# Will this change to a Trainium2 kernel pass its check?

The kernel runs 3 model parts in a row (electra, cnx2, lstm) on the 8 cores of one Trainium2 chip. It is written with Tile and Bass and kept as a source tree under src/, which a build step joins into one file. The check builds it, runs it in the instruction-level simulator with the race detector on, and compares the outputs with a reference. The source before the change passes.

## The change

~~~diff
--- a/src/cnx2/ffn.py
+++ b/src/cnx2/ffn.py
@@ -4,8 +4,7 @@
 from src.common.pe import zero
 from src.common.views import windows
 Act = mybir.ActivationFunctionType
-UP = ((3, 0), (3, 1), (2, 1))
-DOWN = (((0, 0), (0, 1), (1, 0), (1, 1), (2, 0), (2, 1)), ((3, 0), (3, 1), (0, 0), (0, 1), (1, 0), (1, 1)))
+UP = ((3, 0), (3, 1), (0, 0))
 def up(env, s, b):
     nc, a, pe, act, dve = env.nc, env.arena, s.pe, s.act, s.dve
     s.need(nc.tensor, f"c_wup{b}", "ones", "zeros")
@@ -30,59 +29,45 @@
         pe.hold(nc.scalar, marks[m])
         g = act(nc.scalar.activation(a["c_hid"][:, m, :], ps[m], Act.Gelu_apprx_tanh, bias=a[f"c_bup{b}"][:, m:m + 1]))
         s.give(UP[m], act, g)
-        s.note(f"c_hid{m}", (act, g))
         act.hold(nc.vector, g)
         q = dve(nc.vector.scalar_tensor_tensor(out=a["c_junk"][:, m, :], in0=a["c_hid"][:, m, :], scalar=1.0, in1=a["c_hid"][:, m, :], op0=Op.mult, op1=Op.mult, accum_out=a["c_ssq"][:, m:m + 1]))
     s.note("c_ssq", (dve, q))
+    s.note("c_hid", (act, g))
     s.done(pe, pe.n, "c_hall0", "c_hall1", f"c_wup{b}")
     s.done(act, g, f"c_bup{b}")
     s.done(dve, dve.n, "c_junk", "c_ssq")
-def down(env, s, b, part, mails, hooks):
+def down(env, s, b, mail):
     nc, a, pe, act, dve = env.nc, env.arena, s.pe, s.act, s.dve
-    w, hid, ls = a[f"c_wdown{b}"], a[("c_hid", "c_hidg")[part]], a[f"c_col{b}"][:, COL["ls"]:COL["ls"] + KT]
-    banks, ps, evac = DOWN[part], {}, []
-    def product(k, ms):
-        if k not in ps:
-            ps[k] = s.take(banks[k])
-            if banks[k][0] == 3:
-                for edge in (slice(0, PAD), slice(PAD + POS, 2 * PAD + POS)):
-                    nc.tensor.matmul(ps[k][:, edge], lhsT=a["ones"][:], rhs=a["zeros"][:, 0:PAD], start=True, stop=True)
-        for m in ms:
-            mm = nc.tensor.matmul(ps[k][:, PAD:PAD + POS], lhsT=w[:, m, 128 * k:128 * k + 128], rhs=hid[:, m, :], start=m == 0, stop=m == MT - 1)
-        return mm
-    if part == 0:
-        env.stream.hold(nc.tensor, f"c_wdown{b}")
-        for m in (0, 1):
-            s.need(nc.tensor, f"c_hid{m}")
-            for k in range(KT - 1):
-                product(k, [m])
-        s.need(nc.tensor, "c_hid2")
-    else:
-        s.need(nc.tensor, f"c_hidg{MT - 1}")
+    ps = [s.take((k // 2, k % 2)) for k in range(KT)]
+    w, evac, ls = a[f"c_wdown{b}"], [], a[f"c_col{b}"][:, COL["ls"]:COL["ls"] + KT]
+    env.stream.hold(nc.tensor, f"c_wdown{b}")
+    s.need(nc.tensor, "c_hid_0")
+    for k in range(KT):
+        nc.tensor.matmul(ps[k][:, PAD:PAD + POS], lhsT=w[:, 0, 128 * k:128 * k + 128], rhs=a["c_hid"][:, 0, :], start=True, stop=False)
+    s.need(nc.tensor, "c_hid_1", "c_hid_2")
     for e in (nc.scalar, nc.vector):
-        for mail in mails:
-            mail.sent.hold(e, mail.sent.n)
+        mail[0].sent.hold(e, mail[0].sent.n)
+        mail[1].sent.hold(e, mail[1].sent.n)
     for k in range(KT):
-        mark = pe(product(k, range(MT) if part or k == KT - 1 else [MT - 1]))
+        for m in (1, 2):
+            mm = nc.tensor.matmul(ps[k][:, PAD:PAD + POS], lhsT=w[:, m, 128 * k:128 * k + 128], rhs=a["c_hid"][:, m, :], start=False, stop=m == 2)
+        mark = pe(mm)
         src = windows(ps[k], 0, OWN, 8, WIN)
-        dst = a["c_send"][:, 2 * part + k // HK, :, :].rearrange("p s (k t) -> p s k t", k=HK)[:, :, k % HK, :]
+        dst = a["c_send"][:, k // HK, :, :].rearrange("p s (k t) -> p s k t", k=HK)[:, :, k % HK, :]
         if k % 2 == 0:
             pe.hold(nc.scalar, mark)
             evac.append((act, act(nc.scalar.activation(dst, src, Act.Copy, scale=ls[:, k:k + 1]))))
         else:
             pe.hold(nc.vector, mark)
             evac.append((dve, dve(nc.vector.tensor_scalar_mul(dst, src, ls[:, k:k + 1]))))
-        s.give(banks[k], *evac[k])
-        if k in hooks:
-            hooks[k]()
+        s.give((k // 2, k % 2), *evac[k])
         if k % HK == HK - 1:
             h = k // HK
             for line, m in evac[-2:]:
                 line.hold(nc.gpsimd, m)
-            i = 2 * part + h
-            arrived = mails[h].send(env, a["c_recv"][:, i, :, :], a["c_send"][:, i, :, :].rearrange("p s f -> p (s f)"), "rearrange", "R p (S f) -> S p R f")
-            s.note(f"c_recv{i}", (mails[h].arrived, arrived))
-    s.done(pe, pe.n, f"c_wdown{b}", "c_hid", "c_hidg")
+            arrived = mail[h].send(env, a["c_recv"][:, h, :, :], a["c_send"][:, h, :, :].rearrange("p s f -> p (s f)"), "rearrange", "R p (S f) -> S p R f")
+            s.note(f"c_recv{h}", (mail[h].arrived, arrived))
+    s.done(pe, pe.n, f"c_wdown{b}", "c_hid")
     s.done(act, act.n, "c_send", f"c_col{b}")
     s.done(dve, dve.n, "c_send", f"c_col{b}")
 
--- a/src/cnx2/finish.py
+++ b/src/cnx2/finish.py
@@ -1,6 +1,5 @@
 from concourse.alu_op_type import AluOpType as Op
-from src.cnx2.config import HALO, HK, OWN, PAD, WIN
-from src.common.pe import spin
+from src.cnx2.config import HALO, HK, OWN, WIN
 from src.common.views import spread
 PART = HK * WIN
 def enter(env, s):
@@ -16,42 +15,32 @@
     pool(nc.gpsimd.tensor_scalar(out=x[:, :, 0:HALO], in0=x[:, :, 0:HALO], scalar1=a["edge"][:, 0:1], scalar2=None, op0=Op.mult))
     s.note("c_x'", (pool, pool(nc.gpsimd.tensor_scalar(out=x[:, :, WIN - HALO:], in0=x[:, :, WIN - HALO:], scalar1=a["edge"][:, 1:2], scalar2=None, op0=Op.mult))))
     s.done(pool, pool.n, "c_x", "c_xb", f"c_lsb{b}", "edge")
-def total(env, s, bank, i):
-    a, ps = env.arena, s.take(bank)[:, PAD:PAD + PART]
-    s.need(env.nc.tensor, f"c_recv{i}")
-    for r in range(8):
-        mm = env.nc.tensor.matmul(ps, lhsT=a["ident"][:], rhs=a["c_recv"][:, i, r, :], start=r == 0, stop=r == 7)
-    s.pe.hold(env.nc.vector, s.pe(mm))
-    return ps.rearrange("p (k t) -> p k t", k=HK)
-def add(env, s):
-    dve, x = s.dve, env.arena["c_x"]
-    s.need(env.nc.vector, "c_x'")
+def add(env, s, last):
+    nc, a, dve, x = env.nc, env.arena, s.dve, env.arena["c_x"]
+    s.need(nc.vector, "c_x'")
+    marks, parts = [], []
     for h in range(2):
-        ps, xs = total(env, s, (2, h), h), x[:, HK * h:HK * h + HK, :]
-        m = dve(env.nc.vector.tensor_tensor(out=xs, in0=ps, in1=xs, op=Op.add))
-        s.give((2, h), dve, m)
-        s.note(f"c_x{h}", (dve, m))
-        spin(env, s, (1, 1), 1)
-def add_weighed(env, s, last):
-    nc, a, dve, x, factor = env.nc, env.arena, s.dve, env.arena["c_x"], env.arena["c_den"][:, 1:2]
-    plus = lambda out, ps, xs: dve(nc.vector.scalar_tensor_tensor(out=out, in0=ps, scalar=factor, in1=xs, op0=Op.mult, op1=Op.add))
-    s.need(nc.vector, "c_factor", "c_x0", "c_x1")
-    marks, parts, own = [], [], slice(HALO, HALO + OWN)
-    for h in range(2):
-        ps, xs = total(env, s, (3, h), 2 + h), x[:, HK * h:HK * h + HK, :]
+        bank = s.take((3, h))
+        s.need(nc.tensor, f"c_recv{h}")
+        for r in range(8):
+            mm = nc.tensor.matmul(bank[:, 0:PART], lhsT=a["ident"][:], rhs=a["c_recv"][:, h, r, :], start=r == 0, stop=r == 7)
+        m = s.pe(mm)
+        s.pe.hold(nc.vector, m)
+        ps, xs = bank[:, 0:PART].rearrange("p (k t) -> p k t", k=HK), x[:, HK * h:HK * h + HK, :]
         if last:
-            marks.append(plus(a["c_y1"][:, h, :].rearrange("p (k t) -> p k t", k=HK), ps[:, :, own], xs[:, :, own]))
+            y = a["c_y1"][:, h, :].rearrange("p (k t) -> p k t", k=HK)
+            marks.append(dve(nc.vector.tensor_tensor(out=y, in0=ps[:, :, HALO:HALO + OWN], in1=xs[:, :, HALO:HALO + OWN], op=Op.add)))
             s.give((3, h), dve, marks[h])
             s.note(f"c_y1{h}", (dve, marks[h]))
         else:
-            marks.append(plus(a["c_xb"][:, HK * h:HK * h + HK, :], ps, xs))
+            marks.append(dve(nc.vector.tensor_tensor(out=a["c_xb"][:, HK * h:HK * h + HK, :], in0=ps, in1=xs, op=Op.add)))
             parts.append((ps, xs))
     if not last:
         s.note("c_xb", (dve, marks[1]))
     for h, (ps, xs) in enumerate(parts):
-        m = plus(xs, ps, xs)
+        m = dve(nc.vector.tensor_tensor(out=xs, in0=ps, in1=xs, op=Op.add))
         s.give((3, h), dve, m)
         s.note("c_x", (dve, m))
     s.done(s.pe, s.pe.n, "ident", "c_recv")
-    s.done(dve, dve.n, "c_x", "c_den", "c_y1" if last else "c_xb")
+    s.done(dve, dve.n, "c_x", "c_y1" if last else "c_xb")
 
--- a/src/cnx2/layer.py
+++ b/src/cnx2/layer.py
@@ -2,8 +2,8 @@
 from src.common.exchange import Mail
 from src.common.pe import spin
 def run(env, s, loads):
-    h_mail, a_mail, y_mail = ([Mail(env, f"c_{n}{h}", renew=h == 0 and n != "a") for h in range(2)] for n in "hay")
-    z_mail = Mail(env, "c_z")
+    h_mail, y_mail = ([Mail(env, f"c_{n}{h}", renew=h == 0) for h in range(2)] for n in "hy")
+    z_mail = Mail(env, "c_z", renew=True)
     def load(mail):
         env.stream.issue(s, loads.pop(0), gate=(mail.sent, mail.sent.n))
     s.meet(env.nc.scalar, env.nc.vector)
@@ -20,22 +20,20 @@
         spin(env, s, (1, 0), (7, 9)[b])
         ffn.up(env, s, b)
         response.share(env, s, b, z_mail)
-        ffn.down(env, s, b, 0, a_mail, {1: lambda: response.weigh(env, s)})
-        ffn.down(env, s, b, 1, y_mail, {})
-        spin(env, s, (2, 0), 2)
-        finish.add(env, s)
-        response.factor(env, s)
+        load(z_mail)
+        spin(env, s, (3, 0), (7, 5)[b])
         if b == 0:
-            load(y_mail[0])
             prepare.diagonals(env, s, 1, 5, 7)
-        spin(env, s, (2, 0), 1)
-        finish.add_weighed(env, s, b == 1)
+        response.scale(env, s)
+        ffn.down(env, s, b, y_mail)
+        load(y_mail[0])
+        spin(env, s, (3, 1), 3)
+        finish.add(env, s, b == 1)
     for h in range(2):
         s.need(env.nc.gpsimd, f"c_y1{h}")
         m = h_mail[h].send(env, env.arena["y1all"][:, h, :, :], env.arena["c_y1"][:, h, :], "repeat", "R p f -> S p R f")
         s.note(f"y1all{h}", (h_mail[h].arrived, m))
         h_mail[h].close(s, [f"c_hall{h}", "y1all"], [f"c_h{h}", "c_y1"])
-        for mail in (a_mail[h], y_mail[h]):
-            mail.close(s, ["c_recv"], ["c_send"])
+        y_mail[h].close(s, ["c_recv"], ["c_send"])
     z_mail.close(s, ["c_sizes"], ["c_ssq"])
 
--- a/src/cnx2/plan.py
+++ b/src/cnx2/plan.py
@@ -10,8 +10,8 @@
     ("c_mean", (128, OWN), F32), ("c_std", (128, OWN), F32), ("c_rstd", (128, OWN), F32),
     ("c_h0", (128, HK * OWN), BF16), ("c_h1", (128, HK * OWN), BF16), ("c_hid", (128, MT, POS), BF16), ("c_junk", (128, MT, POS), BF16),
     ("c_ssq", (128, 4), F32), ("c_size", (128, 3), F32), ("c_sizes", (128, 8, 3), F32), ("c_gs", (128, 4), F32), ("c_den", (128, 4), F32),
-    ("c_junk2", (128, 24), F32),
-    ("c_send", (128, 4, 8, HK * WIN), BF16), ("c_recv", (128, 4, 8, HK * WIN), BF16), ("c_hidg", (128, MT, POS), BF16),
+    ("c_scale", (128, 4), F32), ("c_junk2", (128, 24), F32),
+    ("c_send", (128, 2, 8, HK * WIN), BF16), ("c_recv", (128, 2, 8, HK * WIN), BF16),
 ]
 MAIL = [("c_hall0", (128, 8, HK * OWN), BF16), ("c_hall1", (128, 8, HK * OWN), BF16)]
 KEPT = [("c_y1", (128, 2, HK * OWN), BF16), ("y1all", (128, 2, 8, HK * OWN), BF16), ("y1t", (128, KT, POS), BF16)]
--- a/src/cnx2/response.py
+++ b/src/cnx2/response.py
@@ -1,6 +1,6 @@
 from concourse import mybir
 from concourse.alu_op_type import AluOpType as Op
-from src.cnx2.config import COL, GRN_EPS, MT, PAD
+from src.cnx2.config import COL, GRN_EPS, MT
 from src.common import tables
 Act = mybir.ActivationFunctionType
 def share(env, s, b, mail):
@@ -15,25 +15,28 @@
     s.note("c_gs", (s.pool, gs))
     s.done(s.act, m, "c_size", "c_ssq", "tiny")
     s.done(s.pool, gs, "c_gs", "c_size", f"c_col{b}")
-def weigh(env, s):
-    nc, a, dve = env.nc, env.arena, s.dve
-    s.need(nc.vector, "c_gs", "c_hid2")
-    for m in range(MT):
-        s.note(f"c_hidg{m}", (dve, dve(nc.vector.tensor_scalar_mul(a["c_hidg"][:, m, :], a["c_hid"][:, m, :], a["c_gs"][:, m:m + 1]))))
-    s.done(dve, dve.n, "c_hid", "c_gs", "c_hidg")
-def factor(env, s):
+def scale(env, s):
     nc, a, pe, act, dve = env.nc, env.arena, s.pe, s.act, s.dve
-    bank, den = s.take((0, 0))[:, PAD:PAD + 24], a["c_den"]
+    bank, den, sc, hid = s.take((3, 1)), a["c_den"], a["c_scale"], a["c_hid"]
+    dve.hold(nc.tensor, dve.n)
     s.need(nc.scalar, "c_sizes")
     m = act(nc.scalar.activation(a["c_sizes"][:], a["c_sizes"][:], Act.Sqrt, bias=a["tiny"][:]))
     act.hold(nc.tensor, m)
-    m = pe(nc.tensor.matmul(bank, lhsT=a["mean32"][:], rhs=a["c_sizes"][:].rearrange("p r m -> p (r m)"), start=True, stop=True))
+    m = pe(nc.tensor.matmul(bank[:, 0:24], lhsT=a["mean32"][:], rhs=a["c_sizes"][:].rearrange("p r m -> p (r m)"), start=True, stop=True))
     pe.hold(nc.vector, m)
-    m = dve(nc.vector.tensor_scalar(out=a["c_junk2"][:], in0=bank, scalar1=1.0, scalar2=GRN_EPS, op0=Op.mult, op1=Op.add, accum_out=den[:, 0:1]))
-    s.give((0, 0), dve, m)
+    m = dve(nc.vector.tensor_scalar(out=a["c_junk2"][:], in0=bank[:, 0:24], scalar1=1.0, scalar2=GRN_EPS, op0=Op.mult, op1=Op.add, accum_out=den[:, 0:1]))
+    s.give((3, 1), dve, m)
     dve.hold(nc.vector, m)
-    s.note("c_factor", (dve, dve(nc.vector.reciprocal(den[:, 1:2], den[:, 0:1]))))
+    m = dve(nc.vector.reciprocal(den[:, 1:2], den[:, 0:1]))
+    dve.hold(nc.vector, m)
+    s.need(nc.vector, "c_gs", "c_hid")
+    m = dve(nc.vector.tensor_scalar(out=sc[:, 0:MT], in0=a["c_gs"][:, 0:MT], scalar1=den[:, 1:2], scalar2=1.0, op0=Op.mult, op1=Op.add))
+    dve.hold(nc.vector, m)
+    dve.hold(nc.scalar, m)
+    s.note("c_hid_0", (dve, dve(nc.vector.tensor_scalar_mul(hid[:, 0, :], hid[:, 0, :], sc[:, 0:1]))))
+    s.note("c_hid_1", (act, act(nc.scalar.activation(hid[:, 1, :], hid[:, 1, :], Act.Copy, scale=sc[:, 1:2]))))
+    s.note("c_hid_2", (dve, dve(nc.vector.tensor_scalar_mul(hid[:, 2, :], hid[:, 2, :], sc[:, 2:3]))))
     s.done(pe, pe.n, "c_sizes", "mean32")
-    s.done(act, act.n, "c_sizes")
-    s.done(dve, dve.n, "c_junk2", "c_den")
+    s.done(act, act.n, "c_hid", "c_scale", "c_sizes")
+    s.done(dve, dve.n, "c_hid", "c_junk2", "c_den", "c_gs", "c_scale")
 
--- a/src/electra/leave.py
+++ b/src/electra/leave.py
@@ -27,11 +27,15 @@
     s.done(pe, pe.n, "e_nx")
     s.done(act, act.n, "col_a")
     s.done(dve, dve.n, "col_a")
-def share(env, s):
-    a, mail = env.arena, Mail(env, "e_y0")
-    s.need(env.nc.gpsimd, "e_y0")
-    mail.send(env, a["e_y0all"][:], a["e_y0"][:], "repeat", "R p f -> S p R f")
-    mail.close(s, ["e_y0all"], ["e_y0"])
+class Share:
+    def __init__(self, env):
+        self.env, self.mail = env, Mail(env, "e_y0")
+    def quarter(self, s, i):
+        a, cols = self.env.arena, slice(128 * i, 128 * i + 128)
+        s.need(self.env.nc.gpsimd, "e_y0")
+        self.mail.send(self.env, a["e_y0all"][:, :, cols], a["e_y0"][:, cols], "repeat", "R p f -> S p R f")
+        if i == 3:
+            self.mail.close(s, ["e_y0all"], ["e_y0"])
 def store(env):
     nc, a, y = env.nc, env.arena, env.outs[0]
     al = a["e_y0all"]
--- a/src/lstm/layer.py
+++ b/src/lstm/layer.py
@@ -12,36 +12,36 @@
     4: ["0.project"], 5: ["0.flip", "0.share_x"], 6: ["0.scale", "0.up"], 7: ["0.turn", "0.down0"], 8: ["0.down12", "0.share_parts", "1.project"],
     9: ["1.flip", "1.share_x", "0.total", "0.share_out"], 10: ["1.scale", "1.up"], 11: ["1.turn", "1.down0", "2.project"],
 }
-LAST_WAIT = ["2.flip", "2.share_x", "1.down12", "1.share_parts"]
-TAIL = ["3.project", "3.flip", "3.share_x", "2.scale", "2.up", "3.scale", "3.up", "2.turn", "3.turn", "1.total", "1.share_out", "2.down",
-        "2.share_parts", "3.down", "3.share_parts", "2.total", "2.share_out", "3.total", "3.share_out"]
+LAST_WAIT = ["2.flip", "2.share_x"]
+TAIL = ["3.project", "1.down12", "3.flip", "3.share_x", "1.share_parts", "2.scale", "2.up", "3.scale", "3.up", "2.turn", "3.turn", "2.down",
+        "2.share_parts", "3.down", "3.share_parts", "1.total", "1.share_out", "2.total", "2.share_out", "3.total", "3.share_out"]
 RESIDUAL = {1: 0, 2: 1, 7: 2, 9: 3}
+STORES = {5: "e_y0all", 6: "l_y1r"}
 def run(env, s, loads):
     mails = {n: Mail(env, f"l_{n}") for n in ("x0", "x1", "p0", "p1", "p3", "o0", "o1", "o2", "o3")}
     posts = [Post(env, s, g, steps, mails[f"x{g % 2}"], mails[("p0", "p1", "p0", "p3")[g]], mails[f"o{g}"], g == 3) for g, steps in enumerate(TILES)]
-    rec = Recurrence(env, s)
+    rec, y0 = Recurrence(env, s), leave.Share(env)
     tables.warm(env, s, Act.Sigmoid)
     rows.gather(env, s)
     for i in range(STEPS):
-        step(env, s, rec, posts, i)
+        step(env, s, rec, posts, i, y0)
         if loads:
             env.stream.issue(s, loads.pop(0), gate=(s.dve, rec.copied))
-        if i == 10:
-            s.done(s.dve, rec.copied, "l_y1r")
+        if i in STORES:
+            s.done(s.dve, rec.copied, STORES[i])
     assert not loads
     tables.warm(env, s, Act.Sqrt)
     for name in LAST_WAIT:
         stage(posts, name)
     rec.close()
     rec.mails[(STEPS - 1) % 2].arrived.hold(env.nc.tensor, rec.arrived[STEPS])
-    s.done(rec.mails[(STEPS - 1) % 2].arrived, rec.arrived[STEPS], "e_y0all")
     for name in TAIL:
         stage(posts, name)
     return posts
 def stage(posts, name):
     g, what = name.split(".")
     getattr(posts[int(g)], what)()
-def step(env, s, rec, posts, i):
+def step(env, s, rec, posts, i, y0):
     nc = env.nc
     if i == 0:
         env.stream.hold(nc.tensor, "l_bin", "l_win", "l_wback")
@@ -65,8 +65,8 @@
         rec.bias(i + 1)
         rec.gates_x(i + 1, range(0, 8))
     rec.share(i)
-    if i == 7:
-        leave.share(env, s)
+    if i < 4:
+        y0.quarter(s, i)
     if i + 1 < STEPS:
         rec.gates_x(i + 1, range(8, SLOTS))
     if i == 3:
--- a/src/schedule.py
+++ b/src/schedule.py
@@ -27,11 +27,11 @@
         thin = lambda queue, a, b: lloads.w_back(env, queue)[a:b]
         w0, w1 = (cloads.weights(env, b) for b in range(2))
         electra.run(env, s, cloads.small(env, 0),
-                    lambda: w0[0:1] + thin("sp", 0, 18) + w0[1:] + lloads.initial(env),
+                    lambda: w0[0:1] + thin("sp", 0, 18) + lloads.initial(env),
                     lambda i: ((lloads.state(env), cloads.small(env, 1)), (thin("pool", 18, 32),))[i])
         w_in, mlp = lloads.w_in(env), lloads.mlp(env)
         wo, up, md = mlp[0:8], mlp[8:16], mlp[16:19]
-        pauses = [w1[0:1] + w_in[0:2], w1[1:] + w_in[2:5], w_in[5:8], lloads.mlp_small(env) + up[0:3], up[3:6], up[6:8] + wo[0:2], wo[2:8],
+        pauses = [w0[1:] + w1[0:1], w1[1:] + w_in[0:2], w_in[2:6], w_in[6:8] + wo[0:4], wo[4:8] + up[0:4], up[4:8] + lloads.mlp_small(env),
                   md[0:1], md[1:2], md[2:3]]
         cnx2.run(env, s, pauses)
         posts = lstm.run(env, s, pauses)
~~~

## Review

The change rewrites ffn.py, finish.py, response.py, layer.py and the cnx2 plan, and moves load and e_y0 sharing points in schedule.py and lstm/layer.py. Which files does src/ hold?

~~~text
$ wc -l src/*
    1 src/NAME
  206 src/build.py
   10 src/cnx2/config.py
   70 src/cnx2/conv.py
   87 src/cnx2/ffn.py
   56 src/cnx2/finish.py
   40 src/cnx2/layer.py
   10 src/cnx2/loads.py
   17 src/cnx2/plan.py
   26 src/cnx2/prepare.py
   38 src/cnx2/response.py
   27 src/common/arena.py
   23 src/common/columns.py
   27 src/common/constants.py
   17 src/common/env.py
   28 src/common/exchange.py
   15 src/common/fold.py
   45 src/common/lines.py
   17 src/common/map.py
   23 src/common/norm.py
    9 src/common/pe.py
   34 src/common/stream.py
    6 src/common/tables.py
   12 src/common/views.py
   92 src/electra/attend.py
    8 src/electra/config.py
   73 src/electra/ffn.py
   24 src/electra/layer.py
   39 src/electra/leave.py
   30 src/electra/loads.py
   24 src/electra/plan.py
   62 src/electra/qkv.py
   48 src/electra/rows.py
   10 src/lstm/config.py
   86 src/lstm/layer.py
   31 src/lstm/loads.py
   24 src/lstm/plan.py
  205 src/lstm/post.py
   58 src/lstm/prepare.py
   69 src/lstm/recur.py
   35 src/lstm/rows.py
   13 src/main.py
   44 src/schedule.py
 1819 total
~~~

The list shows the common helpers lines.py, exchange.py, arena.py, map.py and stream.py that decide memory, semaphores and queues. How do need, give, take, done, note and meet work in lines.py?

~~~text
$ cat -n src/common/lines.py | sed -n '1,45p'
1	from contextlib import contextmanager
2	class Line:
3	    def __init__(self, tc, name, step=1, fresh=False):
4	        self.sem, self.step, self.n, self.name = tc.alloc_semaphore(name, fresh=fresh), step, 0, name
5	    def __call__(self, inst):
6	        inst.then_inc(self.sem, self.step)
7	        self.n += self.step
8	        return self.n
9	    def hold(self, engine, mark):
10	        engine.wait_ge(self.sem, mark)
11	class Section:
12	    def __init__(self, env, done):
13	        self.env, self.done_at, self.board, self.credit = env, done, {}, {}
14	        self.pe, self.act, self.dve, self.pool = env.lines
15	    def done(self, line, mark, *names):
16	        whole = [self.env.arena[n][:] if isinstance(n, str) else self.env.arena.pair_of(n) for n in names]
17	        self.done_at.setdefault((line.sem, mark), []).extend(whole)
18	    def close_lines(self):
19	        for line in (*self.env.lines, *self.env.transfers):
20	            if line.n:
21	                self.done_at.setdefault((line.sem, line.n), [])
22	    def note(self, name, *marks):
23	        self.board[name] = marks
24	    def need(self, engine, *names):
25	        for name in names:
26	            for line, mark in self.board[name]:
27	                line.hold(engine, mark)
28	    def meet(self, *engines):
29	        for engine in engines:
30	            for line in self.env.lines:
31	                line.hold(engine, line.n)
32	    def give(self, bank, line, mark):
33	        self.credit[bank] = (line, mark)
34	    def take(self, bank):
35	        if bank in self.credit:
36	            line, mark = self.credit.pop(bank)
37	            line.hold(self.env.nc.tensor, mark)
38	        return self.env.arena.banks[bank[0]][:, bank[1], :]
39	@contextmanager
40	def section(env, name):
41	    done = {}
42	    with env.tc.tile_critical(name=name, done=done):
43	        sec = Section(env, done)
44	        yield sec
45	        sec.close_lines()
~~~

lines.py 34-38 show that take waits only on a credit that give left. How does Mail send, renew and close in exchange.py?

~~~text
$ cat -n src/common/exchange.py | sed -n '1,28p'
1	from src.common.lines import Line
2	ARRIVED = 16
3	class Mail:
4	    def __init__(self, env, name, renew=False):
5	        self.name, self.renew, self.outs = name, renew, []
6	        self.arrived = Line(env.tc, f"{name}_in", ARRIVED, fresh=True)
7	        env.transfers.append(self.arrived)
8	        self.own(env)
9	    def own(self, env):
10	        self.sent = Line(env.tc, f"{self.name}_out{len(self.outs) or ''}", env.nc.gpsimd.remote_dma_broadcast_local_sem_inc)
11	        self.outs.append(self.sent)
12	        env.transfers.append(self.sent)
13	    def send(self, env, dst, src, kind, pattern, **sizes):
14	        if self.renew and self.sent.n:
15	            self.own(env)
16	        env.nc.gpsimd.remote_dma_broadcast_einops(dst, src, self.arrived.sem, self.sent.sem, sizes=sizes or None, **{kind: pattern})
17	        self.arrived.n += ARRIVED
18	        self.sent.n += self.sent.step
19	        return self.arrived.n
20	    def close(self, s, dst, src):
21	        s.done(self.arrived, self.arrived.n, *dst)
22	        for sent in self.outs:
23	            s.done(sent, sent.n, *src)
24	def hello(env, s):
25	    a, mail = env.arena, Mail(env, "hello")
26	    s.need(env.nc.gpsimd, "half")
27	    mail.send(env, a["hello"][:].rearrange("p (r f) -> p r f", f=1), a["half"][0:1, 0:1], "repeat", "R p f -> S p R f")
28	    mail.close(s, ["hello"], ["half"])
~~~

exchange.py 14-19 shows one arrived line and, for a mail with renew set, a new sent line at each send after the first. In what order does cnx2 layer.py run these pieces before the change?

~~~text
$ cat -n src/cnx2/layer.py | sed -n '1,40p'
1	from src.cnx2 import conv, ffn, finish, prepare, response
2	from src.common.exchange import Mail
3	from src.common.pe import spin
4	def run(env, s, loads):
5	    h_mail, a_mail, y_mail = ([Mail(env, f"c_{n}{h}", renew=h == 0 and n != "a") for h in range(2)] for n in "hay")
6	    z_mail = Mail(env, "c_z")
7	    def load(mail):
8	        env.stream.issue(s, loads.pop(0), gate=(mail.sent, mail.sent.n))
9	    s.meet(env.nc.scalar, env.nc.vector)
10	    for b in range(2):
11	        conv.norm(env, s, conv.conv(env, s, b, lambda k: k % 4 if b == 0 else k))
12	        conv.share(env, s, h_mail)
13	        if b == 0:
14	            finish.enter(env, s)
15	        finish.residual(env, s, b)
16	        prepare.fold_up(env, s, b)
17	        if b == 0:
18	            prepare.diagonals(env, s, 1, 2, 5)
19	        load(h_mail[0])
20	        spin(env, s, (1, 0), (7, 9)[b])
21	        ffn.up(env, s, b)
22	        response.share(env, s, b, z_mail)
23	        ffn.down(env, s, b, 0, a_mail, {1: lambda: response.weigh(env, s)})
24	        ffn.down(env, s, b, 1, y_mail, {})
25	        spin(env, s, (2, 0), 2)
26	        finish.add(env, s)
27	        response.factor(env, s)
28	        if b == 0:
29	            load(y_mail[0])
30	            prepare.diagonals(env, s, 1, 5, 7)
31	        spin(env, s, (2, 0), 1)
32	        finish.add_weighed(env, s, b == 1)
33	    for h in range(2):
34	        s.need(env.nc.gpsimd, f"c_y1{h}")
35	        m = h_mail[h].send(env, env.arena["y1all"][:, h, :, :], env.arena["c_y1"][:, h, :], "repeat", "R p f -> S p R f")
36	        s.note(f"y1all{h}", (h_mail[h].arrived, m))
37	        h_mail[h].close(s, [f"c_hall{h}", "y1all"], [f"c_h{h}", "c_y1"])
38	        for mail in (a_mail[h], y_mail[h]):
39	            mail.close(s, ["c_recv"], ["c_send"])
40	    z_mail.close(s, ["c_sizes"], ["c_ssq"])
~~~

layer.py 7-29 shows three loads gated on h_mail[0] and y_mail[0]; the change adds a gate on z_mail. How do up and down in ffn.py use banks, waits and marks before the change?

~~~text
$ cat -n src/cnx2/ffn.py | sed -n '1,80p'
1	from concourse import mybir
2	from concourse.alu_op_type import AluOpType as Op
3	from src.cnx2.config import COL, HK, KT, MT, OWN, PAD, POS, WIN
4	from src.common.pe import zero
5	from src.common.views import windows
6	Act = mybir.ActivationFunctionType
7	UP = ((3, 0), (3, 1), (2, 1))
8	DOWN = (((0, 0), (0, 1), (1, 0), (1, 1), (2, 0), (2, 1)), ((3, 0), (3, 1), (0, 0), (0, 1), (1, 0), (1, 1)))
9	def up(env, s, b):
10	    nc, a, pe, act, dve = env.nc, env.arena, s.pe, s.act, s.dve
11	    s.need(nc.tensor, f"c_wup{b}", "ones", "zeros")
12	    for k in range(KT if b == 0 else 0):
13	        zero(env, s.take((k // 2, k % 2)))
14	    ps = [s.take(bank)[:, PAD:PAD + POS] for bank in UP]
15	    hall = [a[f"c_hall{h}"][:].rearrange("p r (k t) -> p r k t", k=HK) for h in range(2)]
16	    def part(m, h):
17	        for i in range(HK):
18	            k = HK * h + i
19	            mm = nc.tensor.matmul(ps[m].rearrange("p (r t) -> p r t", t=OWN), lhsT=a[f"c_wup{b}"][:, k, 128 * m:128 * m + 128],
20	                                  rhs=hall[h][:, :, i, :], start=k == 0, stop=k == KT - 1)
21	        return mm
22	    s.need(nc.tensor, "c_hall0")
23	    part(0, 0)
24	    part(1, 0)
25	    s.need(nc.tensor, "c_hall1")
26	    marks = [pe(part(0, 1)), pe(part(1, 1))]
27	    part(2, 0)
28	    marks.append(pe(part(2, 1)))
29	    for m in range(MT):
30	        pe.hold(nc.scalar, marks[m])
31	        g = act(nc.scalar.activation(a["c_hid"][:, m, :], ps[m], Act.Gelu_apprx_tanh, bias=a[f"c_bup{b}"][:, m:m + 1]))
32	        s.give(UP[m], act, g)
33	        s.note(f"c_hid{m}", (act, g))
34	        act.hold(nc.vector, g)
35	        q = dve(nc.vector.scalar_tensor_tensor(out=a["c_junk"][:, m, :], in0=a["c_hid"][:, m, :], scalar=1.0, in1=a["c_hid"][:, m, :], op0=Op.mult, op1=Op.mult, accum_out=a["c_ssq"][:, m:m + 1]))
36	    s.note("c_ssq", (dve, q))
37	    s.done(pe, pe.n, "c_hall0", "c_hall1", f"c_wup{b}")
38	    s.done(act, g, f"c_bup{b}")
39	    s.done(dve, dve.n, "c_junk", "c_ssq")
40	def down(env, s, b, part, mails, hooks):
41	    nc, a, pe, act, dve = env.nc, env.arena, s.pe, s.act, s.dve
42	    w, hid, ls = a[f"c_wdown{b}"], a[("c_hid", "c_hidg")[part]], a[f"c_col{b}"][:, COL["ls"]:COL["ls"] + KT]
43	    banks, ps, evac = DOWN[part], {}, []
44	    def product(k, ms):
45	        if k not in ps:
46	            ps[k] = s.take(banks[k])
47	            if banks[k][0] == 3:
48	                for edge in (slice(0, PAD), slice(PAD + POS, 2 * PAD + POS)):
49	                    nc.tensor.matmul(ps[k][:, edge], lhsT=a["ones"][:], rhs=a["zeros"][:, 0:PAD], start=True, stop=True)
50	        for m in ms:
51	            mm = nc.tensor.matmul(ps[k][:, PAD:PAD + POS], lhsT=w[:, m, 128 * k:128 * k + 128], rhs=hid[:, m, :], start=m == 0, stop=m == MT - 1)
52	        return mm
53	    if part == 0:
54	        env.stream.hold(nc.tensor, f"c_wdown{b}")
55	        for m in (0, 1):
56	            s.need(nc.tensor, f"c_hid{m}")
57	            for k in range(KT - 1):
58	                product(k, [m])
59	        s.need(nc.tensor, "c_hid2")
60	    else:
61	        s.need(nc.tensor, f"c_hidg{MT - 1}")
62	    for e in (nc.scalar, nc.vector):
63	        for mail in mails:
64	            mail.sent.hold(e, mail.sent.n)
65	    for k in range(KT):
66	        mark = pe(product(k, range(MT) if part or k == KT - 1 else [MT - 1]))
67	        src = windows(ps[k], 0, OWN, 8, WIN)
68	        dst = a["c_send"][:, 2 * part + k // HK, :, :].rearrange("p s (k t) -> p s k t", k=HK)[:, :, k % HK, :]
69	        if k % 2 == 0:
70	            pe.hold(nc.scalar, mark)
71	            evac.append((act, act(nc.scalar.activation(dst, src, Act.Copy, scale=ls[:, k:k + 1]))))
72	        else:
73	            pe.hold(nc.vector, mark)
74	            evac.append((dve, dve(nc.vector.tensor_scalar_mul(dst, src, ls[:, k:k + 1]))))
75	        s.give(banks[k], *evac[k])
76	        if k in hooks:
77	            hooks[k]()
78	        if k % HK == HK - 1:
79	            h = k // HK
80	            for line, m in evac[-2:]:
~~~

ffn.py 12-14 zeroes six banks in layer 0. Which banks and columns do the convolution and norm in conv.py use in each layer, and which waits order them?

~~~text
$ cat -n src/cnx2/conv.py | sed -n '1,70p'
1	from concourse import mybir
2	from concourse.alu_op_type import AluOpType as Op
3	from src.cnx2.config import CH, HK, KT, OWN, PAD, TAPS
4	from src.common import tables
5	from src.common.pe import spin
6	from src.common.views import repeat
7	Act = mybir.ActivationFunctionType
8	HALF = HK * OWN
9	def conv(env, s, b, source):
10	    nc, a, out = env.nc, env.arena, []
11	    s.need(nc.tensor, "c_xb", f"c_diag{b}")
12	    for h in range(2):
13	        ps = s.take((0, h))[:, PAD:PAD + HALF]
14	        for i in range(HK):
15	            for j in range(TAPS):
16	                mm = nc.tensor.matmul(ps[:, OWN * i:OWN * i + OWN], lhsT=a[f"c_diag{b}"][:, KT * j + HK * h + i, :],
17	                                      rhs=a["c_xb"][:, source(HK * h + i), j:j + OWN], start=j == 0, stop=j == TAPS - 1)
18	        out.append(s.pe(mm))
19	    s.done(s.pe, s.pe.n, f"c_diag{b}", "c_xb")
20	    return out
21	def norm(env, s, conved):
22	    nc, a, pe, act, dve = env.nc, env.arena, s.pe, s.act, s.dve
23	    mean, std, rstd = a["c_mean"], a["c_std"], a["c_rstd"]
24	    us = [a.banks[0][:, h, PAD:PAD + HALF].rearrange("p (k t) -> p k t", k=HK) for h in range(2)]
25	    half = lambda name, h: a[name][:, HK * h:HK * h + HK, :]
26	    pe.hold(nc.scalar, conved[0])
27	    copied = [(act, act(nc.scalar.activation(half("c_u", 0), us[0], Act.Copy)))]
28	    pe.hold(nc.vector, conved[1])
29	    copied.append((dve, dve(nc.vector.tensor_copy(out=half("c_u", 1), in_=us[1]))))
30	    spin(env, s, (1, 0), 1)
31	    total = s.take((2, 1))[:, PAD:PAD + OWN]
32	    for h in range(2):
33	        copied[h][0].hold(nc.tensor, copied[h][1])
34	        for k in range(HK * h, HK * h + HK):
35	            mm = nc.tensor.matmul(total, lhsT=a["ones"][:], rhs=a["c_u"][:, k, :], start=k == 0, stop=k == KT - 1)
36	    m = pe(mm)
37	    spin(env, s, (1, 0), 2)
38	    pe.hold(nc.vector, m)
39	    m = dve(nc.vector.tensor_scalar(out=mean[:], in0=total, scalar1=1.0 / CH, scalar2=None, op0=Op.mult))
40	    s.give((2, 1), dve, m)
41	    dve.hold(nc.vector, m)
42	    squares = s.take((2, 0))[:, PAD:PAD + OWN]
43	    act.hold(nc.vector, copied[0][1])
44	    for h in range(2):
45	        m = dve(nc.vector.tensor_tensor(out=half("c_c", h), in0=us[h], in1=repeat(mean[:], HK), op=Op.subtract))
46	        s.give((0, h), dve, m)
47	        dve.hold(nc.scalar, m)
48	        m = act(nc.scalar.activation(half("c_sq", h), half("c_c", h), Act.Square))
49	        act.hold(nc.tensor, m)
50	        for k in range(HK * h, HK * h + HK):
51	            mm = nc.tensor.matmul(squares, lhsT=a["ones"][:], rhs=a["c_sq"][:, k, :], start=k == 0, stop=k == KT - 1)
52	    m = pe(mm)
53	    pe.hold(nc.scalar, m)
54	    m = act(nc.scalar.activation(std[:], squares, Act.Sqrt, scale=1.0 / CH, bias=a["eps6"][:]))
55	    s.give((2, 0), act, m)
56	    act.hold(nc.vector, m)
57	    m = dve(nc.vector.reciprocal(rstd[:], std[:]))
58	    dve.hold(nc.vector, m)
59	    for h in range(2):
60	        out = a[f"c_h{h}"][:].rearrange("p (k t) -> p k t", k=HK)
61	        s.note(f"c_h{h}", (dve, dve(nc.vector.tensor_tensor(out=out, in0=half("c_c", h), in1=repeat(rstd[:], HK), op=Op.mult))))
62	    tables.warm(env, s, Act.Gelu_apprx_tanh)
63	    s.done(pe, pe.n, "c_u", "c_sq")
64	    s.done(act, act.n, "c_u", "c_sq", "c_c", "c_std")
65	    s.done(dve, dve.n, "c_u", "c_mean", "c_c", "c_std", "c_rstd", "c_h0", "c_h1")
66	def share(env, s, mails):
67	    for h in range(2):
68	        s.need(env.nc.gpsimd, f"c_h{h}")
69	        m = mails[h].send(env, env.arena[f"c_hall{h}"][:], env.arena[f"c_h{h}"][:], "repeat", "R p f -> S p R f")
70	        s.note(f"c_hall{h}", (mails[h].arrived, m))
~~~

conv.py 13-42 uses (0, h), (2, 1), (2, 0) and spins whole (1, 0). The hazards are early loads over live tiles, bank pads, reused c_recv, sent renewals and e_y0 quarters. Which order and offsets does map.py give the tiles of the three parts?

~~~text
$ cat -n src/common/map.py | sed -n '1,17p'
1	from src.cnx2 import plan as cnx2
2	from src.common import constants
3	from src.common.arena import TOTAL
4	from src.electra import plan as electra
5	from src.lstm import plan as lstm
6	def place(a):
7	    small = a.stack(0, constants.PLAN + cnx2.CONSTS + cnx2.SHARED + lstm.CONSTS)
8	    weights = a.stack(small, electra.WEIGHTS)
9	    assert a.stack(small, lstm.MLP + lstm.POST_ROWS) <= weights
10	    kept = a.stack(weights, electra.KEPT + cnx2.MAIL + cnx2.KEPT)
11	    state = a.stack(kept, lstm.STATE)
12	    bridge = a.stack(state, electra.CONSTS + electra.BRIDGE)
13	    work = max(a.stack(bridge, electra.FRONT), a.stack(bridge, electra.BACK), a.stack(state, cnx2.WORK))
14	    cweights = a.stack(work, cnx2.WEIGHTS)
15	    assert a.stack(work, lstm.POST) <= cweights
16	    end = a.stack(cweights, lstm.RECUR + lstm.STORED)
17	    assert end <= TOTAL
~~~

map.py 7-16 overlays lstm.MLP and POST_ROWS on electra.WEIGHTS, and POST on cnx2.WEIGHTS; cnx2 WORK lies over electra work memory. Which lstm tiles lie in MLP, POST, STATE, RECUR and STORED?

~~~text
$ cat -n src/lstm/plan.py | sed -n '1,24p'
1	from src.common.arena import BF16, F32
2	from src.lstm.config import BATCH, H, MID, ROWS, SLOTS, STEPS, UNITS, V
3	RECUR = [("l_win", (128, SLOTS, 4, UNITS), BF16), ("l_wback", (128, SLOTS, 4, UNITS), BF16)]
4	MLP = [("l_wmup", (128, SLOTS, MID), BF16), ("l_wmdown", (128, 3, H), BF16), ("l_wo", (128, SLOTS, UNITS), BF16)]
5	CONSTS = [
6	    ("l_bin", (128, 4, UNITS), BF16), ("l_bo", (128, UNITS), BF16), ("l_bmd", (128, UNITS), BF16), ("l_stage", (27, 128), BF16),
7	    ("l_col", (128, 27), F32), ("l_colb", (128, 27), BF16), ("l_bmup", (128, 3), F32),
8	]
9	STATE = [
10	    ("l_h0", (BATCH, H), BF16), ("l_h0p", (BATCH, H), BF16), ("l_c0", (128, V), BF16), ("l_hT", (128, STEPS + 1, SLOTS * BATCH), BF16),
11	    ("l_if", (128, 2, 2 * V), F32), ("l_o", (128, 2, V), F32), ("l_gc", (128, 2 * V), F32), ("l_m", (128, 2 * V), F32), ("l_tc", (128, V), F32),
12	    ("l_h", (128, V), BF16), ("l_hs", (V, 2, 128), BF16),
13	]
14	POST_ROWS = [
15	    ("l_staged", (27, 128), BF16), ("l_y1r", (128, 3, 768), BF16), ("l_tr", (128, SLOTS, ROWS), BF16), ("l_X", (128, 2, SLOTS, ROWS), BF16), ("l_z", (128, 2, MID), BF16), ("l_mean", (128, MID), F32),
16	    ("l_hid", (128, 2, 3, ROWS), BF16), ("l_xT", (UNITS // 2, 2, 2, ROWS), BF16), ("l_xs", (128, 2, UNITS), BF16),
17	]
18	POST = [
19	    ("l_xres", (128, 2, UNITS), F32), ("l_xo", (128, 4, UNITS), F32),
20	    ("l_st", (128, 2, 6), F32), ("l_stall", (128, 2, 8, 6), F32), ("l_mv", (128, 2, 8), F32),
21	    ("l_psend", (128, 2, H), BF16), ("l_precv", (128, 4, 8, UNITS), BF16),
22	    ("l_own", (128, 2, UNITS), BF16), ("l_out2", (128, 8, UNITS), BF16), ("l_out3", (128, 8, UNITS), BF16),
23	]
24	STORED = [(f"l_out{g}", (128, 8, UNITS), BF16) for g in range(2)]
~~~

Early loads: plan.py 4 puts wo and up in MLP. Where do c_w tiles, e_y0, e_y0all, l_y1r and stream.hold occur over src/, and which lines wait on them?

~~~text
$ grep -rnE 'e_y0|l_y1r|stream\.hold|c_wdown|c_wup|cloads|def weights' src
src/electra/layer.py:7:    env.stream.hold(env.nc.sync, "e_wv")
src/electra/rows.py:13:    env.stream.hold(nc.gpsimd, "e_res", "e_vec")
src/electra/rows.py:35:    env.stream.hold(nc.tensor, "e_wo")
src/electra/plan.py:24:KEPT = [("e_y0", (KEEP, D), BF16), ("e_y0all", (KEEP, HEADS, D), BF16)]
src/electra/leave.py:31:    a, mail = env.arena, Mail(env, "e_y0")
src/electra/leave.py:32:    s.need(env.nc.gpsimd, "e_y0")
src/electra/leave.py:33:    mail.send(env, a["e_y0all"][:], a["e_y0"][:], "repeat", "R p f -> S p R f")
src/electra/leave.py:34:    mail.close(s, ["e_y0all"], ["e_y0"])
src/electra/leave.py:37:    al = a["e_y0all"]
src/electra/ffn.py:32:    env.stream.hold(nc.tensor, "e_brow")
src/electra/ffn.py:36:        env.stream.hold(nc.tensor, "e_wup", first=g + 1)
src/electra/ffn.py:56:        env.stream.hold(nc.tensor, "e_wdown", first=half + 1)
src/electra/ffn.py:66:    m = pool(nc.gpsimd.tensor_tensor(out=a["e_y0"][:], in0=a["e_nx"][:], in1=vec[:, 4, :], op=Op.mult))
src/electra/ffn.py:68:    s.note("e_y0", (pool, pool(nc.gpsimd.tensor_tensor(out=a["e_y0"][:], in0=a["e_y0"][:], in1=vec[:, 5, :], op=Op.add))))
src/electra/ffn.py:72:    s.done(pool, pool.n, "e_vec", "e_bias", "e_x1", "e_nx", "e_y0")
src/electra/qkv.py:9:    pe, act, dve, hold = s.pe, s.act, s.dve, env.stream.hold
src/cnx2/ffn.py:11:    s.need(nc.tensor, f"c_wup{b}", "ones", "zeros")
src/cnx2/ffn.py:19:            mm = nc.tensor.matmul(ps[m].rearrange("p (r t) -> p r t", t=OWN), lhsT=a[f"c_wup{b}"][:, k, 128 * m:128 * m + 128],
src/cnx2/ffn.py:37:    s.done(pe, pe.n, "c_hall0", "c_hall1", f"c_wup{b}")
src/cnx2/ffn.py:42:    w, hid, ls = a[f"c_wdown{b}"], a[("c_hid", "c_hidg")[part]], a[f"c_col{b}"][:, COL["ls"]:COL["ls"] + KT]
src/cnx2/ffn.py:54:        env.stream.hold(nc.tensor, f"c_wdown{b}")
src/cnx2/ffn.py:85:    s.done(pe, pe.n, f"c_wdown{b}", "c_hid", "c_hidg")
src/cnx2/prepare.py:19:    nc, a, col, w = env.nc, env.arena, env.arena[f"c_col{b}"], env.arena[f"c_wup{b}"]
src/cnx2/prepare.py:20:    env.stream.hold(nc.tensor, f"c_wup{b}")
src/cnx2/prepare.py:24:    s.note(f"c_wup{b}", (s.dve, m))
src/cnx2/prepare.py:26:    s.done(s.dve, m, f"c_wup{b}", f"c_bup{b}", f"c_col{b}")
src/cnx2/loads.py:7:def weights(env, b):
src/cnx2/loads.py:9:    return [Load(f"c_wup{b}", a[f"c_wup{b}"][:], ins[f"cnx2_w_up{b}"].rearrange("(k p) c -> p k c", p=128)),
src/cnx2/loads.py:10:            Load(f"c_wdown{b}", a[f"c_wdown{b}"][:], ins[f"cnx2_w_down{b}"].rearrange("(m p) c -> p m c", p=128))]
src/schedule.py:2:from src.cnx2 import loads as cloads
src/schedule.py:28:        w0, w1 = (cloads.weights(env, b) for b in range(2))
src/schedule.py:29:        electra.run(env, s, cloads.small(env, 0),
src/schedule.py:31:                    lambda i: ((lloads.state(env), cloads.small(env, 1)), (thin("pool", 18, 32),))[i])
src/common/columns.py:14:        env.stream.hold(nc.tensor, stage)
src/lstm/layer.py:30:            s.done(s.dve, rec.copied, "l_y1r")
src/lstm/layer.py:37:    s.done(rec.mails[(STEPS - 1) % 2].arrived, rec.arrived[STEPS], "e_y0all")
src/lstm/layer.py:47:        env.stream.hold(nc.tensor, "l_bin", "l_win", "l_wback")
src/lstm/rows.py:29:        c = s.act(nc.scalar.activation(a["l_y1r"][:, t, 384 * h:384 * h + 384], ps[:, 0:384], Act.Copy))
src/lstm/rows.py:31:    s.note(f"l_y1r{t}", (s.act, c))
src/lstm/rows.py:33:    s.done(s.act, c, "l_y1r")
(52 lines in all)
~~~

fold_up holds PE on c_wup1 within layer 1, ahead of up. TAIL moves 1.down12, 1.share_parts and 1.total past stages of tile 3. Which banks, slots and waits does post.py use, from project on?

~~~text
$ cat -n src/lstm/post.py | sed -n '1,80p'
1	from concourse import bass, mybir
2	from concourse.alu_op_type import AluOpType as Op
3	from src.common import norm
4	from src.common.pe import transpose
5	from src.lstm.config import BATCH, EPS, MID, SLOTS, UNITS, weight_slot
6	Act = mybir.ActivationFunctionType
7	HALF = UNITS // 2
8	RINGS = {"project": (2, 0), "flip": (2, 1), "up": (3, 0), "turn": (2, 1), "down": ((3, 1), (2, 0), (2, 1)), "total": (3, 0)}
9	LAST = {"project": (0, 0), "flip": (0, 1), "up": (1, 0), "turn": (1, 1), "down": ((0, 0), (0, 1), (1, 0)), "total": (1, 1)}
10	class Post:
11	    def __init__(self, env, s, g, steps, x_mail, p_mail, o_mail, last):
12	        self.env, self.s, self.g, self.a, self.nc, self.steps, self.last = env, s, g, env.arena, env.nc, steps, last
13	        self.r, self.ring, self.banks = BATCH * len(steps), g % 2, LAST if last else RINGS
14	        self.x_mail, self.p_mail, self.o_mail = x_mail, p_mail, o_mail
15	    def note(self, key, *marks):
16	        self.s.note(f"{key}{self.g}", *marks)
17	    def need(self, engine, *keys):
18	        self.s.need(engine, *(f"{key}{self.g}" for key in keys))
19	    def before(self, key, engine, n=1):
20	        if self.g >= n:
21	            self.s.need(engine, f"{key}{self.g - n}")
22	    def residual(self):
23	        a, g, r, row = self.a, self.g, self.r, BATCH * self.steps[0]
24	        rows = slice(row % 128, row % 128 + r)
25	        src = a["l_y1r"][rows, row // 128, bass.ds(self.env.pid["pool"] % 4 * UNITS, UNITS)]
26	        self.s.need(self.nc.gpsimd, f"l_y1r{row // 128}")
27	        self.env.stream.hold(self.nc.gpsimd, "l_bo")
28	        self.before("xo_made", self.nc.gpsimd, 2)
29	        if rows.start:
30	            self.s.pool.hold(self.nc.gpsimd, self.s.pool.n)
31	        self.note("xres", (self.s.pool, self.s.pool(self.nc.gpsimd.tensor_tensor(out=a["l_xres"][0:r, self.ring, :], in0=src, in1=a["l_bo"][rows, :], op=Op.add))))
32	        if rows.start:
33	            self.s.pool.hold(self.nc.gpsimd, self.s.pool.n)
34	        self.s.done(self.s.pool, self.s.pool.n, "l_bo", "l_xres")
35	    def keep(self, step):
36	        a, s, k = self.a, self.s, BATCH * self.steps.index(step)
37	        if self.r == BATCH:
38	            return
39	        if k == 0:
40	            self.before("kept_read", self.nc.vector)
41	        m = s.dve(self.nc.vector.tensor_copy(out=a["l_tr"][:, :, k:k + BATCH], in_=a["l_hT"][:, step + 1, :].rearrange("p (c b) -> p c b", b=BATCH)))
42	        self.note("kept", (s.dve, m))
43	        s.done(s.dve, m, "l_tr", "l_hT")
44	    def project(self):
45	        a, nc, s, g, r = self.a, self.nc, self.s, self.g, self.r
46	        ps, xo = s.take(self.banks["project"])[0:r, 0:UNITS], a["l_xo"][0:r, g, :]
47	        if r == BATCH:
48	            h = lambda c: a["l_hT"][:, self.steps[0] + 1, BATCH * c:BATCH * c + BATCH]
49	        else:
50	            self.need(nc.tensor, "kept")
51	            h = lambda c: a["l_tr"][:, c, 0:r]
52	        self.env.stream.hold(nc.tensor, "l_wo")
53	        for c in range(SLOTS):
54	            mm = nc.tensor.matmul(ps, lhsT=h(c), rhs=a["l_wo"][:, weight_slot(c), :], start=c == 0, stop=c == SLOTS - 1)
55	        m = s.pe(mm)
56	        self.note("kept_read", (s.pe, m))
57	        s.pe.hold(nc.vector, m)
58	        self.need(nc.vector, "xres")
59	        x = s.dve(nc.vector.tensor_tensor(out=xo, in0=ps, in1=a["l_xres"][0:r, self.ring, :], op=Op.add))
60	        s.give(self.banks["project"], s.dve, x)
61	        self.note("xo_made", (s.dve, x))
62	        s.dve.hold(nc.scalar, x)
63	        s.dve.hold(nc.vector, x)
64	        self.before("x_sent", nc.vector, 2)
65	        self.before("flipped", nc.scalar, 2)
66	        c = s.act(nc.scalar.activation(a["l_xs"][0:r, self.ring, :], xo, Act.Copy))
67	        self.note("xs", (s.act, c))
68	        st = s.dve(nc.vector.bn_stats(out=a["l_st"][0:r, self.ring, :], in_=xo))
69	        self.note("st", (s.dve, st), (s.act, c))
70	        s.done(s.pe, m, "l_hT", "l_tr", "l_wo")
71	        s.done(s.act, c, "l_xs", "l_xo")
72	        s.done(s.dve, st, "l_xres", "l_xo", "l_st")
73	    def flip(self):
74	        a, nc, s, r = self.a, self.nc, self.s, self.r
75	        ps, xs = s.take(self.banks["flip"]), a["l_xs"][0:r, self.ring, :]
76	        self.need(nc.tensor, "xs")
77	        for h in range(2):
78	            mm = transpose(self.env, ps[0:HALF, r * h:r * h + r], xs[:, HALF * h:HALF * h + HALF], a["ident"][0:r, 0:r])
79	        m = s.pe(mm)
80	        self.note("flipped", (s.pe, m))
~~~

post.py 8-9 gives tile 3 its own banks, and 1.down12 keeps (2, 0) and (2, 1). Which banks, slots and waits do the later stages up, turn and down use?

~~~text
$ cat -n src/lstm/post.py | sed -n '81,160p'
81	        s.pe.hold(nc.vector, m)
82	        self.before("x_sent", nc.vector, 2)
83	        c = s.dve(nc.vector.tensor_copy(out=a["l_xT"][:, self.ring, :, 0:r], in_=ps[0:HALF, 0:2 * r].rearrange("p (h r) -> p h r", h=2)))
84	        s.give(self.banks["flip"], s.dve, c)
85	        self.note("xT", (s.dve, c))
86	        s.done(s.pe, m, "l_xs", "ident")
87	        s.done(s.dve, c, "l_xT")
88	    def share_x(self):
89	        a, env, nc, mail, r, i = self.a, self.env, self.nc, self.x_mail, self.r, self.ring
90	        self.need(nc.gpsimd, "st")
91	        self.need(nc.gpsimd, "xT")
92	        mail.send(env, a["l_stall"][0:r, i, :, :], a["l_st"][0:r, i, :], "repeat", "R p f -> S p R f")
93	        for h in range(2):
94	            m = mail.send(env, a["l_X"][:, i, 6 * h:6 * h + 6, 0:r], a["l_xT"][:, i, h, 0:r], "repeat", "R (k q) f -> S (q R) k f", k=6, q=16)
95	        self.note("x", (mail.arrived, m))
96	        self.note("x_sent", (mail.sent, mail.sent.n))
97	        env.stream.hold(nc.gpsimd, "l_bmd")
98	        xo = a["l_xo"][0:r, self.g, :]
99	        self.note("xo", (self.s.pool, self.s.pool(nc.gpsimd.tensor_tensor(out=xo, in0=xo, in1=a["l_bmd"][0:r, :], op=Op.add))))
100	        mail.close(self.s, ["l_X", "l_stall"], ["l_xT", "l_st"])
101	        self.s.done(self.s.pool, self.s.pool.n, "l_xo", "l_bmd")
102	    def scale(self):
103	        a, nc, s, r, i = self.a, self.nc, self.s, self.r, self.ring
104	        self.need(nc.vector, "x")
105	        root = "act" if self.last or self.g == 2 else "pool"
106	        m = norm.row_scale(self.env, s, a["l_stall"][0:r, i, :, :].rearrange("p r f -> p (r f)"), 8, a["l_mv"][0:r, i, :], EPS, root=root)
107	        self.note("scale", (s.dve if root == "act" else s.pool, m))
108	        s.done(s.dve, s.dve.n, "l_stall", "l_mv")
109	        s.done(s.pool, s.pool.n, "l_mv", "half")
110	        s.done(s.act, s.act.n, "l_mv")
111	    def up(self):
112	        a, nc, s, r, i = self.a, self.nc, self.s, self.r, self.ring
113	        ps = s.take(self.banks["up"])[0:r, 0:MID]
114	        self.need(nc.tensor, "x")
115	        s.need(nc.tensor, "l_wmup")
116	        for k in range(SLOTS):
117	            mm = nc.tensor.matmul(ps, lhsT=a["l_X"][:, i, k, 0:r], rhs=a["l_wmup"][:, k, :], start=k == 0, stop=k == SLOTS - 1)
118	        m = s.pe(mm)
119	        s.pe.hold(nc.vector, m)
120	        self.need(nc.vector, "scale")
121	        self.before("turned", nc.vector, 2)
122	        z = s.dve(nc.vector.tensor_scalar_mul(a["l_z"][0:r, i, :], ps, a["l_mv"][0:r, i, 2:3]))
123	        s.give(self.banks["up"], s.dve, z)
124	        self.note("z", (s.dve, z))
125	        s.done(s.pe, m, "l_X", "l_wmup")
126	        s.done(s.dve, z, "l_z", "l_mv")
127	    def turn(self):
128	        a, nc, s, r, i = self.a, self.nc, self.s, self.r, self.ring
129	        ps = s.take(self.banks["turn"])[:, 0:3 * r].rearrange("p (m r) -> p m r", m=3)
130	        self.need(nc.tensor, "z")
131	        for m in range(3):
132	            mm = transpose(self.env, ps[:, m, :], a["l_z"][0:r, i, 128 * m:128 * m + 128], a["ident"][0:r, 0:r])
133	        mark = s.pe(mm)
134	        self.note("turned", (s.pe, mark))
135	        s.pe.hold(nc.scalar, mark)
136	        s.need(nc.scalar, "l_bmup")
137	        self.before("hid_read", nc.scalar, 2)
138	        for m in range(3):
139	            h = s.act(nc.scalar.activation(a["l_hid"][:, i, m, 0:r], ps[:, m, :], Act.Relu, bias=a["l_bmup"][:, m:m + 1]))
140	        s.give(self.banks["turn"], s.act, h)
141	        self.note("hid", (s.act, h))
142	        s.done(s.pe, mark, "l_z", "ident")
143	        s.done(s.act, h, "l_hid", "l_bmup")
144	    def down(self, ns=range(3)):
145	        a, nc, s, r, i = self.a, self.nc, self.s, self.r, self.ring
146	        self.need(nc.tensor, "hid")
147	        self.env.stream.hold(nc.tensor, "l_wmdown")
148	        for e in (nc.scalar, nc.vector):
149	            self.before("p_sent", e, 2)
150	        for n in ns:
151	            bank = self.banks["down"][n]
152	            ps = s.take(bank)[0:r, :]
153	            for m in range(3):
154	                mm = nc.tensor.matmul(ps, lhsT=a["l_hid"][:, i, m, 0:r], rhs=a["l_wmdown"][:, m, 512 * n:512 * n + 512], start=m == 0, stop=m == 2)
155	            m = s.pe(mm)
156	            out = a["l_psend"][0:r, i, 512 * n:512 * n + 512]
157	            if n == 1:
158	                s.pe.hold(nc.scalar, m)
159	                mark = (s.act, s.act(nc.scalar.activation(out, ps, Act.Copy)))
160	            else:
~~~

How does leave.py store read e_y0all, and on which queue?

~~~text
$ cat -n src/electra/leave.py | sed -n '1,39p'
1	from concourse import mybir
2	from concourse.alu_op_type import AluOpType as Op
3	from src.common.exchange import Mail
4	from src.common.pe import spin, transpose
5	from src.electra.config import A_ROWS, B_ROWS, HALO, KEEP, WIN
6	Act = mybir.ActivationFunctionType
7	def turn(env, s, marks):
8	    nc, a, ident, col, pe, act, dve, xb = env.nc, env.arena, env.arena["ident"], env.arena["col_a"], s.pe, s.act, s.dve, env.arena["c_xb"]
9	    for k in range(4):
10	        bank = (1 + k // 2, k % 2)
11	        ps = s.take(bank)[:, 0:WIN]
12	        dve.hold(nc.tensor, marks[k])
13	        m = pe(transpose(env, ps, a["e_nx"][0:WIN, 128 * k:128 * k + 128], ident[0:WIN, 0:WIN]))
14	        spin(env, s, (3, 1), 0 if k < 3 else 3)
15	        if k % 2:
16	            pe.hold(nc.scalar, m)
17	            s.give(bank, act, act(nc.scalar.activation(xb[:, k, :], ps, Act.Identity, bias=col[:, 12 + k:13 + k], scale=col[:, 8 + k:9 + k])))
18	        else:
19	            pe.hold(nc.vector, m)
20	            s.give(bank, dve, dve(nc.vector.tensor_scalar(out=xb[:, k, :], in0=ps, scalar1=col[:, 8 + k:9 + k], scalar2=col[:, 12 + k:13 + k], op0=Op.mult, op1=Op.add)))
21	    act.hold(nc.vector, act.n)
22	    dve.hold(nc.vector, dve.n)
23	    s.need(nc.vector, "edge")
24	    for i, edge in enumerate((slice(0, HALO), slice(WIN - HALO, WIN))):
25	        dve(nc.vector.tensor_scalar(out=xb[:, 0:4, edge], in0=xb[:, 0:4, edge], scalar1=a["edge"][:, i:i + 1], scalar2=None, op0=Op.mult))
26	    s.note("c_xb", (dve, dve.n))
27	    s.done(pe, pe.n, "e_nx")
28	    s.done(act, act.n, "col_a")
29	    s.done(dve, dve.n, "col_a")
30	def share(env, s):
31	    a, mail = env.arena, Mail(env, "e_y0")
32	    s.need(env.nc.gpsimd, "e_y0")
33	    mail.send(env, a["e_y0all"][:], a["e_y0"][:], "repeat", "R p f -> S p R f")
34	    mail.close(s, ["e_y0all"], ["e_y0"])
35	def store(env):
36	    nc, a, y = env.nc, env.arena, env.outs[0]
37	    al = a["e_y0all"]
38	    nc.sync.dma_start(out=y[256:640, :].rearrange("(r p) d -> p r d", p=B_ROWS), in_=al[HALO:HALO + B_ROWS, :, :])
39	    nc.sync.dma_start(out=y[0:256, :].rearrange("(r p) d -> p r d", p=A_ROWS), in_=al[WIN:KEEP, :, :])
~~~

leave.py 38-39 stores e_y0all on the sync queue. The meaning of done was not shown by the lines read and is weighed as open. Does the changed kernel pass the check?

## Verdict

1. The change scales c_hid before one down pass, halves c_send and c_recv, moves weight loads (l_wo and l_wmup earlier, c_wdown0 later), sends e_y0 in quarters and reorders the lstm tail.
2. Banks: take (lines.py 34-38) holds PE on the credit that give left. The third up product moves to (0, 0), columns PAD on; conv.py 13, 31 and 42 start at PAD too, so zeroed edges survive. Scale and finish use bank 3, whose edges the new down does not read.
3. Buffers: scalar and vector hold the earlier y sent marks before rewriting c_send. Remote layer-1 writes to c_recv follow the c_hall exchange, which follows both totals through c_xb.
4. Semaphores: z_mail now renews its sent line because sync waits on it; y_mail[1] does not, but its second send follows those holds.
5. Loads: pop one brings c_wdown0 and c_wup1 before down 0 and fold_up 1; pop two c_wdown1; l_win ends at pop four. l_wo and l_wmup overlay electra.WEIGHTS (map.py 8-9), gated behind the meet at layer.py 9. No wait cycle appears.
6. Tail: 1.share_parts precedes 3.down, as post.py 149 needs; tile 3 has its own banks.
7. Quarters: four times 128 columns.
8. Heaviest risk: earlier done marks for e_y0all and l_y1r. Later accesses read were reads, and arrival 64 stays listed; the semantics of done remain open, likely harmless.

Forecast: passes.

## The check

~~~text
tile_stack_electra_cnx2_lstm.py: 41 modules, 1634 lines
Relative error of output 0 in the simulator: 4.167e-03
Relative error of output 1 in the simulator: 5.171e-03
Relative error of output 2 in the simulator: 6.081e-03
1 passed
~~~

## What the pass rests on

The check passed with relative errors from 4.167e-03 to 6.081e-03, which settles that done opened no fault. The renewed sent line of z_mail, which sync waits on, is the candidate. When do the pages call a wait and an increment a SemaphoreRace?

~~~text
$ grep -rnE 'SemaphoreRace|[Ss]emaphore race' docs
(nothing)
~~~

The grep showed no line in docs/ that names a SemaphoreRace. Which stub or source lines of the libraries name SemaphoreRace or describe when a wait is racy?

~~~text
$ grep -rnE 'SemaphoreRace|semaphore race|RaceCondition|sem_race|racy|race detect' lib/concourse
(library or docs, not printed)
~~~

The grep pointed to race_detector.pyi 41-42, where SemaphoreRace is a kind of RaceCondition, and showed no rule for a wait. Does the detector object to the wait of sync when both z sends increment one sent semaphore?

Safety likely rests on renew=True of z_mail. load(z_mail) makes sync wait on the sent line of the layer-0 send. With renewal the layer-1 send increments another semaphore (exchange.py 14-15). Without it both sends increment c_z_out, and layer 1 reaches its z send with c_wup1, loaded before that gate, so that no line read orders the wait of sync before the second increments. Parts of both sends could meet the first count, and the detector should raise SemaphoreRace on c_z_out.

~~~diff
--- a/src/cnx2/layer.py
+++ b/src/cnx2/layer.py
@@ -3,7 +3,7 @@
 from src.common.pe import spin
 def run(env, s, loads):
     h_mail, y_mail = ([Mail(env, f"c_{n}{h}", renew=h == 0) for h in range(2)] for n in "hy")
-    z_mail = Mail(env, "c_z", renew=True)
+    z_mail = Mail(env, "c_z")
     def load(mail):
         env.stream.issue(s, loads.pop(0), gate=(mail.sent, mail.sent.n))
     s.meet(env.nc.scalar, env.nc.vector)
~~~

The build should succeed and the run should stop with SemaphoreRace on c_z_out, between the wait of the sync engine and the increments of the layer-1 z send on gpsimd; likely no output is compared.

~~~text
tile_stack_electra_cnx2_lstm.py: 41 modules, 1634 lines
E   concourse.bass_interp.WorkerRaceCondition: Worker process crashed during simulation: 1 (exit code 1), 2 (exit code 1), 3 (exit code 1), 4 (exit code 1), 5 (exit code 1), 6 (exit code 1), 7 (exit code 1), 8 (exit code 1)
E   Worker 1 raised bass_rust.SemaphoreRace: Pool (I-1502) increments semaphore 143 from 16 to 32 and is not ordered after SP (I-1193)'s wait for it >= 16, which can be met by Pool (I-1184) (incremented it to 16) and also by this update: on hardware the wait may pass after either.
E   (The other workers' errors are in this exception's `raised`, and on stderr.)
1 failed
~~~

## Why

In src/cnx2/layer.py the change adds load(z_mail), whose gate in layer 0 waits on the sent semaphore of the layer-0 z send. It also creates z_mail with renew=True, so Mail.send in src/common/exchange.py gives the layer-1 send a fresh sent semaphore. With this the check passed. With only renew=True removed, the run stopped with SemaphoreRace: a Pool increment of semaphore 143 from 16 to 32 was not ordered after SP's wait for at least 16, which that increment could also meet. The runs thus isolate the renewal; they do not isolate what keeps the banks, c_send, c_recv, the moved loads or the lstm tail safe.

In the versions that passed, each cnx2 mail whose sent semaphore gated a load took a fresh one for each later send; sharing one for z_mail across both layers failed.

Read before the verdict: src/common/lines.py:1-45, src/common/exchange.py:1-28, src/cnx2/layer.py:1-40, src/cnx2/ffn.py:1-80, src/cnx2/conv.py:1-70, src/common/map.py:1-17, src/lstm/plan.py:1-24, src/lstm/post.py:1-80, src/lstm/post.py:81-160, src/electra/leave.py:1-39.
